# Will this change to a Trainium2 kernel pass its check?

The kernel runs 3 model parts in a row (gpt2xl, stablelm, starcoder3) on the 8 cores of one Trainium2 chip. It is written with Tile and Bass and kept as a source tree under src/, which a build step joins into one file. The check builds it, runs it in the instruction-level simulator with the race detector on, and compares the outputs with a reference. The source before the change passes.

## The change

~~~diff
--- a/src/common/exchange.py
+++ b/src/common/exchange.py
@@ -15,19 +15,21 @@
         sem = self.slot()
         inc = sum(self.cc.remote_dma_broadcast_einops(out, src, remote_sem=sem, sizes=sizes, **{kind: pattern}) for out, src in sends)
         self.cc.wait_inc(sem, inc, acquire=[out for out, _ in sends])
-    def to_rank0(self, out, src):
+    def to_rank0(self, out, *parts):
         cc, sem, m = self.cc, self.slot(), self.m
         peers = [get_cc_xor_peer_info(rank, rank) for rank in range(1, 8)]
         for arm in m.tc.SwitchCoreId([mybir.EngineType.Pool], n=256):
             rank = arm.logical % 8
             if rank:
                 peer = get_cc_xor_peer_info(arm.logical, rank, node_id_4=arm.node_id_4)
-                cc.remote_dma(out[rank], src, remote_sem=sem, pid=peer.peer_pid, routing_id=peer.peer_routing_id,
-                              dma_engine_mask=peer.peer_dma_mask)
+                for at, src in parts:
+                    cc.remote_dma(out[rank, at:at + src.shape[0]], src, remote_sem=sem, pid=peer.peer_pid,
+                                  routing_id=peer.peer_routing_id, dma_engine_mask=peer.peer_dma_mask)
             else:
                 cc.wait_entry_barrier(synchronizes=[out])
-                cc.wait_inc(sem, sum(p.peer_dma_mask.bit_count() for p in peers), acquire=[out[1:8]])
-        m.nc.sync.dma_start(out[0], src)
+                cc.wait_inc(sem, len(parts) * sum(p.peer_dma_mask.bit_count() for p in peers), acquire=[out[1:8]])
+        for at, src in parts:
+            m.nc.sync.dma_start(out[0, at:at + src.shape[0]], src)
 def opened(m, outs, sems):
     return m.tc.collective(replica_groups=CHIP, sems=sems, shared_outs=outs)
 
--- a/src/gpt2xl/config.py
+++ b/src/gpt2xl/config.py
@@ -6,11 +6,13 @@
 FF = 800
 FT = 7
 CHUNKS = [(n * 400, 400) for n in range(4)]
-OCHUNKS = [(0, 448), (448, 448), (896, 448), (1344, 256)]
-ROWS = 96
+ROWS = 112
+HALVES = (slice(0, 48), slice(64, 112))
 CUT = 7
 def place(b):
-    return (b - 2) % 6
+    return (b + 3) % 6
+def row(b):
+    return 16 * place(b) + 16 * (place(b) // 3)
 def krows(k):
     return min(128, D - 128 * k)
 def frows(f):
--- a/src/gpt2xl/exchanges.py
+++ b/src/gpt2xl/exchanges.py
@@ -1,20 +1,16 @@
 from src.gpt2xl import config as c
 def scatter_mix(m, x, half):
-    for blocks in ((0, 2), (2, 3)) if not half else ((0, 3),):
-        lo = 16 * c.place(3 * half + blocks[0])
-        hi = lo + 16 * (blocks[1] - blocks[0])
-        x.scatter("R (S a) i f -> S (i a) R f", (m.mixown[lo:hi, :, :], m.mix[half][:, blocks[0]:blocks[1], :]))
-def gather_h2(m, x):
-    for dst, src in zip(m.h2T, (m.h2own[:, 1, 0:c.CUT], m.h2own[:, 1, c.CUT:], m.h2own[:, 0])):
+    x.scatter("R (S a) i f -> S (i a) R f", (m.mixown[c.HALVES[1 - half]], m.mix[half]))
+def gather_h2(m, x, half):
+    own = m.h2own[half]
+    for dst, src in ((m.h2T[0], own[:, 0:c.CUT]), (m.h2T[1], own[:, c.CUT:])) if half else ((m.h2T[2], own),):
         x.gather("R p f -> S p R f", (dst.rearrange("p r k t -> p r (k t)"), src.rearrange("p k t -> p (k t)")))
 def scatter_part(m, x, b):
     x.scatter("R (S a) n -> S (R a) n", (m.recv[b], m.part[b % 2]))
-ROWS = ((64, (0, 1)), (0, (2, 3, 4, 5)))
 def send_y0(m, x, n):
-    lo, blocks = ROWS[n]
-    x.to_rank0(m.y0all[n], m.y0[lo:lo + 16 * len(blocks), :])
+    x.to_rank0(m.y0all[n], *(((0, m.y0[96:112, :]), (16, m.y0[0:48, :])) if n else ((0, m.y0[64:96, :]),)))
 def store_y0(m, n):
-    for i, b in enumerate(ROWS[n][1]):
+    for i, b in enumerate(((0, 1), (2, 3, 4, 5))[n]):
         m.nc.sync.dma_start(m.outs[0][128 * b:128 * b + 128, :].rearrange("(r a) n -> r a n", r=8), m.y0all[n][:, 16 * i:16 * i + 16, :],
                             cond=m.pid == 0, max_dma_last_dim=1600)
 
--- a/src/gpt2xl/finish.py
+++ b/src/gpt2xl/finish.py
@@ -4,7 +4,7 @@
 from src.gpt2xl import config as c
 ALU = mybir.AluOpType
 def run(m, s, blocks, banks, chunks, after=None):
-    lo, n = 16 * c.place(blocks[0]), 16 * len(blocks)
+    lo, n = c.row(blocks[0]), 16 * len(blocks)
     for i in range(0, len(chunks), 2):
         pair, use = chunks[i:i + 2], [banks[(i + g) % len(banks)] for g in range(2)]
         chains = [[(rows_of(m, 16 * j, n), m.recv[b][:, a:a + size]) for j, b in enumerate(blocks)] for a, size in pair]
--- a/src/gpt2xl/front.py
+++ b/src/gpt2xl/front.py
@@ -1,5 +1,6 @@
 from src.common import consts, warm
 from src.common.lines import section
+from src.gpt2xl import config as c
 from src.gpt2xl import head24, loads, norm1, pads, qkv, vectors
 ORDER = ("S0 S1 C0 S2 T0 C1 S3 T1 V0 C2 S4 T2 v0 V1 C3 S5 T3 v1 V2 C4 A0 v2 T4 C5 S6 A1 T5 C6 A2 T6 "
          "V3 v3 L V4 v4 B0 l V5 v5 B1 B2").split()
@@ -40,7 +41,7 @@
                     loads.out(m, s, centred[4], centred[5])
                     loads.mlp(m, s)
             elif step == "T6":
-                turned[b] = head24.turn(m, s, centred[b], m.xhat[0][0:96, :], m.bank[0:2], g_a)
+                turned[b] = head24.turn(m, s, centred[b], m.xhat[0][0:c.ROWS, :], m.bank[0:2], g_a)
             elif step[0] == "T":
                 turned[b], xhat_free[b] = norm1.turn(m, s, b, centred[b], g_a)
                 if b == 0:
--- a/src/gpt2xl/head24.py
+++ b/src/gpt2xl/head24.py
@@ -7,12 +7,13 @@
 ACT = mybir.ActivationFunctionType
 ALU = mybir.AluOpType
 AX = mybir.AxisListType
+N = c.ROWS
 def turn(m, s, mark, xhat, banks, cols):
     gains, biases = columns(m, 0, 13)
     ps = flip.transposes(m, s, xhat, [(128 * k, c.krows(k)) for k in range(c.KT)], banks, 8, mark)
     return flip.scaled(m, s, ps, lambda k: m.hTown[0:c.krows(k), k, :], gains, biases, cols, first=m.act)
 def project(m, s, bank, bias, *ready):
-    ps = bank.f32[0:96, 0:192]
+    ps = bank.f32[0:N, 0:192]
     mark = gemm.chain(m, s, ps, bank, [(m.hTown[:, k, :], m.w24[:, k, :]) for k in range(c.KT)], *ready)
     m.dve.wait(mark, bias)
     mark = m.dve.tick(m.nc.vector.tensor_tensor(m.qkv24, ps, m.b24, ALU.add))
@@ -20,25 +21,27 @@
     s.last(m.dve, m.qkv24, m.b24, bank.f32)
     return mark
 def split(m, s, bank, ready):
-    ps = bank.bf16[0:64, 0:192]
+    ps = bank.bf16[0:64, 0:2 * N]
     m.pe.wait(ready, *bank.freed)
     for i in range(2):
-        inst = m.nc.tensor.transpose(ps[:, 96 * i:96 * i + 96], m.qkv24[:, 64 * i:64 * i + 64], m.ident[0:96, 0:96])
+        inst = m.nc.tensor.transpose(ps[:, N * i:N * i + N], m.qkv24[:, 64 * i:64 * i + 64], m.ident[0:N, 0:N])
     mark = m.pe.tick(inst)
     s.last(m.pe, m.qkv24, m.ident, bank.f32)
-    flip.copied(m, s, m.act, m.kT24, ps[:, 96:192], mark, bank)
-    flip.copied(m, s, m.act, m.qT24[0:64, :], ps[:, 0:96], mark, bank)
+    flip.copied(m, s, m.act, m.kT24, ps[:, N:2 * N], mark, bank)
+    flip.copied(m, s, m.act, m.qT24[0:64, :], ps[:, 0:N], mark, bank)
 def gather(m, x):
     x.gather("R p t -> S p R t", (m.K24[0:64, :, :], m.kT24))
     x.gather("R p e -> S p R e", (m.V24[:, :, 0:64], m.qkv24[:, 128:192]))
 def load_tables(m, s):
-    own = np.array([128 * ((p + 2) % 6) + a for p in range(6) for a in range(16)], np.float32)
+    own = np.full(N, 1e6, np.float32)
+    for b in range(c.BLOCKS):
+        own[c.row(b):c.row(b) + 16] = 128 * b + np.arange(16)
     core = 16 * np.arange(8, dtype=np.float32)
     data = ((core[:, None] + own[None, :]).reshape(-1), (own[None, :] - core[:, None]).reshape(-1), own, core)
     keys, queries, rows, index = (m.nc.inline_tensor(t, name) for t, name in zip(data, ("t_keys", "t_queries", "t_rows", "t_core")))
-    marks = [m.stream.load(s, dst, [(dst, t[0:768][None, :].partition_broadcast(96))]) for dst, t in zip(m.tables, (keys, queries))]
-    marks.append(m.stream.load(s, m.bounds[0], [(m.bounds[0], rows[0:96][:, None])]))
-    marks.append(m.stream.load(s, m.bounds[1], [(m.bounds[1], index[bass.ds(m.pid, 1)][None, :].partition_broadcast(96))]))
+    marks = [m.stream.load(s, dst, [(dst, t[0:8 * N][None, :].partition_broadcast(N))]) for dst, t in zip(m.tables, (keys, queries))]
+    marks.append(m.stream.load(s, m.bounds[0], [(m.bounds[0], rows[0:N][:, None])]))
+    marks.append(m.stream.load(s, m.bounds[1], [(m.bounds[1], index[bass.ds(m.pid, 1)][None, :].partition_broadcast(N))]))
     return marks
 def masks(m, s, ready):
     g = m.nc.gpsimd
@@ -50,19 +53,19 @@
         m.pool.tick(g.tensor_scalar(m.masks24[i], m.tables[i], m.bounds[2 + i], NEVER, beyond, ALU.mult))
     s.last(m.pool, *m.bounds, *m.tables, *m.masks24)
 def attend(m, s, banks):
-    nc, one = m.nc, m.ident[0:96, 0:96]
+    nc, one, wide = m.nc, m.ident[0:N, 0:N], 4 * N
     marks = []
     for n in range(2):
-        ps = banks[n].f32[0:96, 0:384]
+        ps = banks[n].f32[0:N, 0:wide]
         m.pe.wait(*banks[n].freed)
         nc.tensor.matmul(ps, m.qT24, m.K24[:, 4 * n:4 * n + 4, :], start=True, stop=False)
-        m.dve.wait(m.pe.tick(nc.tensor.matmul(ps, one, m.masks24[0][:, 384 * n:384 * n + 384], start=False, stop=True)))
+        m.dve.wait(m.pe.tick(nc.tensor.matmul(ps, one, m.masks24[0][:, wide * n:wide * n + wide], start=False, stop=True)))
         marks.append(m.dve.tick(nc.vector.tensor_reduce(m.mx24[:, n:n + 1], ps, AX.X, ALU.max)))
         banks[n].freed = (marks[-1],)
     m.dve.wait(marks[-1])
     mark = m.dve.tick(nc.vector.tensor_reduce(m.negm24, m.mx24, AX.X, ALU.max, negate=True))
     s.last(m.dve, m.mx24, m.negm24, banks[0].f32, banks[1].f32)
-    row = banks[4].bf16[0:1, 512:608]
+    row = banks[4].bf16[0:1, 512:512 + N]
     m.pe.wait(mark, *banks[4].freed)
     m.act.wait(m.pe.tick(nc.tensor.transpose(row, m.negm24, one)))
     row = m.act.tick(nc.scalar.copy(m.qT24[64:65, :], row))
@@ -72,14 +75,14 @@
         bank = banks[2 + n]
         m.pe.wait(*bank.freed)
         for r in range(4):
-            nc.tensor.matmul(bank.f32[0:96, 96 * r:96 * r + 96], m.K24[:, 4 * n + r, :], m.qT24, start=not r, stop=False, skip_group_check=True)
-        mask = m.masks24[1][:, 384 * n:384 * n + 384]
-        m.act.wait(m.pe.tick(nc.tensor.matmul(bank.f32[0:96, 0:384], one, mask, start=False, stop=True, skip_group_check=True)))
+            nc.tensor.matmul(bank.f32[0:N, N * r:N * r + N], m.K24[:, 4 * n + r, :], m.qT24, start=not r, stop=False, skip_group_check=True)
+        mask = m.masks24[1][:, wide * n:wide * n + wide]
+        m.act.wait(m.pe.tick(nc.tensor.matmul(bank.f32[0:N, 0:wide], one, mask, start=False, stop=True, skip_group_check=True)))
         out = m.P24[:, 4 * n:4 * n + 4, :].rearrange("p r t -> p (r t)")
-        exps.append(m.act.tick(nc.scalar.activation(out, bank.f32[0:96, 0:384], ACT.Exp, scale=0.125)))
+        exps.append(m.act.tick(nc.scalar.activation(out, bank.f32[0:N, 0:wide], ACT.Exp, scale=0.125)))
         bank.freed = (exps[-1],)
     s.last(m.act, m.qT24, m.P24, *(b.f32 for b in banks[2:5]))
-    ps = banks[4].f32[0:96, 0:65]
+    ps = banks[4].f32[0:N, 0:65]
     m.pe.wait(*exps)
     for r in range(8):
         inst = nc.tensor.matmul(ps, m.P24[:, r, :], m.V24[:, r, :], start=r == 0, stop=r == 7)
--- a/src/gpt2xl/loads.py
+++ b/src/gpt2xl/loads.py
@@ -15,9 +15,10 @@
     return columns(m, s, m.wv, [(0, "w_v", 0, 192)])
 def head24(m, s):
     w = columns(m, s, m.w24, [(64 * i, name, 1536, 64) for i, name in enumerate(("w_q", "w_k", "w_v"))])
-    parts = [(m.xown[16 * c.place(b):16 * c.place(b) + 16, :], m.ins["gpt2xl_x"][bass.ds(m.pid * 16 + 128 * b, 16), :]) for b in range(c.BLOCKS)]
+    todo = [(c.row(b), b) for b in range(c.BLOCKS)] + [(48, 0)]
+    parts = [(m.xown[to:to + 16, :], m.ins["gpt2xl_x"][bass.ds(m.pid * 16 + 128 * b, 16), :]) for to, b in todo]
     x = m.stream.load(s, m.xown, parts)
-    parts = [(m.b24[:, 64 * i:64 * i + 64], m.ins["gpt2xl_" + name][1536:1600][None, :].partition_broadcast(96))
+    parts = [(m.b24[:, 64 * i:64 * i + 64], m.ins["gpt2xl_" + name][1536:1600][None, :].partition_broadcast(c.ROWS))
              for i, name in enumerate(("b_q", "b_k", "b_v"))]
     return w, x, m.stream.load(s, m.b24, parts)
 def out(m, s, *after):
@@ -28,7 +29,7 @@
     m.stream.load(s, m.wdn, tiled(m.wdn, w[0:768, :]))
     m.stream.load(s, m.wdn6, [(m.wdn6[32 * n:32 * n + 32, :], w[768:800, 400 * n:400 * n + 400]) for n in range(4)])
 def bias_out(m, s):
-    m.stream.load(s, m.rowb, [(m.rowb, m.ins["gpt2xl_b_o"][None, :].partition_broadcast(96))])
+    m.stream.load(s, m.rowb, [(m.rowb, m.ins["gpt2xl_b_o"][None, :].partition_broadcast(c.ROWS))])
 def bias_down(m, s):
-    m.stream.load(s, m.rowd, [(m.rowd, m.ins["gpt2xl_b_down"][None, :].partition_broadcast(96))])
+    m.stream.load(s, m.rowd, [(m.rowd, m.ins["gpt2xl_b_down"][None, :].partition_broadcast(c.ROWS))])
 
--- a/src/gpt2xl/norm2.py
+++ b/src/gpt2xl/norm2.py
@@ -4,19 +4,21 @@
 from src.gpt2xl.norm1 import columns
 ALU = mybir.AluOpType
 CUT = 900
-def run(m, s, stats_mark, banks):
-    st, mv = m.st[0][0:c.ROWS, :, :], m.mv[0][0:c.ROWS, :]
-    mark = norm.aggregate(m, s, st, mv, 4, stats_mark)
-    root, mark = norm.scales(m, s, mv, c.EPS, mark)
-    ready = [norm.centred(m, s, line, m.xhat2[:, a:b], m.xres[:, a:b], mv, one)
-             for line, a, b, one in ((m.dve, 0, CUT, root), (m.act, CUT, c.D, mark))]
-    m.pool.wait(mark)
-    pad = m.pool.tick(m.nc.gpsimd.memset(m.h2own[64:128, :, 12, :], 0.0))
-    s.last(m.pool, m.h2own)
+def pad(m, s):
+    m.pool.settle()
+    for t in m.h2own:
+        mark = m.pool.tick(m.nc.gpsimd.memset(t[64:128, 12, :], 0.0))
+    s.last(m.pool, *m.h2own)
+    return mark
+def centre(m, s, half, mark):
+    rows = c.HALVES[half]
+    st, mv, out, x = (t[rows] for t in (m.st[half], m.mv[half], m.xhat2, m.xres))
+    root, mark = norm.scales(m, s, mv, c.EPS, norm.aggregate(m, s, st, mv, 4, mark))
+    return [norm.centred(m, s, line, out[:, a:b], x[:, a:b], mv, one) for line, a, b, one in ((m.dve, 0, CUT, root), (m.act, CUT, c.D, mark))]
+def turn(m, s, half, banks, *ready):
     gains, biases = columns(m, 30, 43)
-    ps = flip.transposes(m, s, m.xhat2, [(128 * k, c.krows(k)) for k in range(c.KT)], banks, 9, *ready)
-    ps = [(t.rearrange("p (h t) -> p h t", h=2), mark, bank) for t, mark, bank in ps]
-    flip.scaled(m, s, ps, lambda k: m.h2own[0:c.krows(k), :, k, :], gains, biases, pad)
+    ps = flip.transposes(m, s, m.xhat2[c.HALVES[half]], [(128 * k, c.krows(k)) for k in range(c.KT)], banks, 7, *ready)
+    flip.scaled(m, s, ps, lambda k: m.h2own[half][0:c.krows(k), k, :], gains, biases)
 def with_bias(m, s):
     m.pool.settle()
     mark = m.pool.tick(m.nc.gpsimd.tensor_tensor(m.xres, m.xres, m.rowd, ALU.add))
--- a/src/gpt2xl/plan.py
+++ b/src/gpt2xl/plan.py
@@ -1,4 +1,4 @@
-from src.common.arena import F32
+from src.common.arena import BF16, F32
 from src.gpt2xl import config as c
 def place(m):
     p = m.arena.place
@@ -13,24 +13,24 @@
     m.xhat = [p(f"centred{i}", "F", 3072 + 3200 * i, [128, c.D]) for i in range(3)]
     m.PT = [p(f"PT{i}", "F", 7680 + 4608 * i, [128, 6, c.HALF]) for i in range(2)]
     m.mix = [p(f"mix{h}", "F", 16896 + 1536 * h, [128, 3, 192]) for h in range(2)]
-    m.mixown = p("mixown", "F", 0, [96, 8, 192])
-    m.mixT = p("mixT", "F", 4096, [128, c.KT, 96])
-    m.xhat2 = p("xhat2", "F", 7680, [96, c.D])
-    m.h2own = p("h2own", "F", 10880, [128, 2, c.KT, 48])
+    m.mixown = p("mixown", "F", 0, [c.ROWS, 8, 192])
+    m.mixT = [p(f"mixT{h}", "F", 4096 + 1248 * h, [128, c.KT, 48]) for h in range(2)]
+    m.xhat2 = p("xhat2", "F", 7680, [c.ROWS, c.D])
+    m.h2own = [p(f"h2own{h}", "F", 10880 + 1248 * h, [128, c.KT, 48]) for h in range(2)]
     m.part = [p(f"part{i}", "F", 4736 + 3200 * i, [128, c.D]) for i in range(2)]
     m.QT = [p(f"QT{h}", "G", 2304 * h, [128, c.SLOTS, c.HALF]) for h in range(2)]
     m.KTr = [p(f"KTr{h}", "G", 4608 + 2304 * h, [128, c.SLOTS, c.HALF]) for h in range(2)]
     m.V = p("V", "G", 9216, [128, c.BLOCKS, c.SLOTS, 65])
     m.hid = [p(f"hid{h}", "G", 5376 * h, [128, 6, c.HALF]) for h in range(2)]
     m.hid6 = [p(f"hid6{h}", "G", 5376 * h + 4608, [128, c.HALF]) for h in range(2)]
-    m.y0 = p("y0own", "G", 10752, [96, c.D])
-    m.xres = p("xres", "H", 0, [96, c.D], F32)
+    m.y0 = p("y0own", "G", 10752, [c.ROWS, c.D])
+    m.xres = p("xres", "H", 0, [c.ROWS, c.D], F32)
     m.wo = p("wo", "A", 0, [128, c.KT, c.D])
     m.wup = p("wup", "B", 0, [128, c.KT, c.FF])
     m.wdn = p("wdn", "B", 21504, [128, 6, c.D])
     m.wdn6 = p("wdn6", "B", 40704, [128, 400])
     m.wup6 = p("wup6", "F", 13408, [128, c.KT, 128])
-    m.rowd = p("rowd", "G", 10752, [96, c.D])
+    m.rowd = p("rowd", "G", 10752, [c.ROWS, c.D])
     m.stage1 = p("stage1", "H", 0, [26, 128])
     m.stage1b = p("stage1b", "H", 256, [3, 128])
     m.stage1c = p("stage1c", "H", 512, [33, 128])
@@ -42,21 +42,23 @@
     m.bv = p("bv", "K", 2528, [128, 192])
     last_head(m, p)
 def last_head(m, p):
-    m.xown = p("xown", "C", 0, [96, c.D])
-    m.rowb = p("rowb", "C", 3200, [96, c.D])
-    m.hTown = p("hTown", "C", 6400, [128, c.KT, 96])
-    m.b24 = p("b24", "C", 8896, [96, 192])
-    m.qkv24 = p("qkv24", "C", 9280, [96, 192])
-    m.kT24 = p("kT24", "C", 9664, [64, 96])
-    m.tables = [p(f"table{i}", "C", 9856 + 3072 * i, [96, 768], F32) for i in range(2)]
-    m.bounds = [p(f"bound{i}", "C", 16000 + 32 * i, [96, 1], F32) for i in range(4)]
-    m.masks24 = [p(f"mask24{i}", "C", 16128 + 1536 * i, [96, 768]) for i in range(2)]
-    m.K24 = p("K24", "C", 19200, [128, 8, 96])
-    m.V24 = p("V24", "C", 20736, [96, 8, 65])
-    m.qT24 = p("qT24", "C", 21792, [128, 96])
-    m.P24 = p("P24", "C", 21984, [96, 8, 96])
-    m.negm24 = p("negm24", "C", 23520, [96, 1])
-    m.mx24 = p("mx24", "C", 23552, [96, 2], F32)
-    m.rinv24 = p("rinv24", "C", 23584, [96, 1], F32)
-    m.mix24 = p("mix24", "C", 23616, [96, 64])
+    n, at = c.ROWS, 0
+    for name, shape, dtype in (
+            ("xown", [n, c.D], BF16), ("rowb", [n, c.D], BF16),
+            ("hTown", [128, c.KT, n], BF16), ("b24", [n, 192], BF16), ("qkv24", [n, 192], BF16), ("kT24", [64, n], BF16),
+            ("table0", [n, 8 * n], F32), ("table1", [n, 8 * n], F32), *((f"bound{i}", [n, 1], F32) for i in range(4)),
+            ("mask240", [n, 8 * n], BF16), ("mask241", [n, 8 * n], BF16),
+            ("mix24", [n, 64], BF16),
+            ("K24", [128, 8, n], BF16),
+            ("V24", [n, 8, 65], BF16), ("qT24", [128, n], BF16), ("P24", [n, 8, n], BF16),
+            ("negm24", [n, 1], BF16), ("mx24", [n, 2], F32), ("rinv24", [n, 1], F32)):
+        if name == "mix24":
+            at = max(at, 20480)
+        size = 4 if dtype == F32 else 2
+        for d in shape[1:]:
+            size *= d
+        setattr(m, name, p(name, "C", at, shape, dtype))
+        at += (size + 31) // 32 * 32
+    m.tables, m.masks24 = [m.table0, m.table1], [m.mask240, m.mask241]
+    m.bounds = [m.bound0, m.bound1, m.bound2, m.bound3]
 
--- a/src/gpt2xl/project.py
+++ b/src/gpt2xl/project.py
@@ -6,31 +6,30 @@
     m.pool.settle()
     m.pool.tick(m.nc.gpsimd.tensor_tensor(m.xres, m.xown, m.rowb, ALU.add))
     s.last(m.pool, m.xres, m.xown, m.rowb)
-def turned(m, s, banks):
-    nc, n = m.nc, c.ROWS
-    pad = m.dve.tick(nc.vector.memset(m.mixT[64:128, 12, :], 0.0))
-    s.last(m.dve, m.mixT)
-    flat = m.mixown.rearrange("p r f -> p (r f)")
+def turned(m, s, half, banks):
+    nc, rows, out, n = m.nc, c.HALVES[half], m.mixT[half], 48
+    pad = m.dve.tick(nc.vector.memset(out[64:128, 12, :], 0.0))
+    s.last(m.dve, out)
+    flat = m.mixown[rows].rearrange("p r f -> p (r f)")
     ps = flip.transposes(m, s, flat, [(128 * k, 128) for k in range(12)], banks, 8)
     last = banks[1].bf16[0:64, 4 * n:5 * n]
-    mark = m.pe.tick(nc.tensor.transpose(last, m.mix24, m.ident[0:n, 0:n]))
+    mark = m.pe.tick(nc.tensor.transpose(last, m.mix24[rows], m.ident[rows, rows]))
     s.last(m.pe, m.mix24, banks[1].f32)
-    a = flip.copied(m, s, m.dve, m.mixT[:, 0:8, :], banks[0].bf16[:, 0:8 * n].rearrange("p (k t) -> p k t", t=n), ps[0][1], banks[0])
-    b = flip.copied(m, s, m.act, m.mixT[:, 8:12, :], banks[1].bf16[:, 0:4 * n].rearrange("p (k t) -> p k t", t=n), mark, banks[1])
-    b = flip.copied(m, s, m.act, m.mixT[0:64, 12, :], last, mark, banks[1])
+    a = flip.copied(m, s, m.dve, out[:, 0:8, :], banks[0].bf16[:, 0:8 * n].rearrange("p (k t) -> p k t", t=n), ps[0][1], banks[0])
+    b = flip.copied(m, s, m.act, out[:, 8:12, :], banks[1].bf16[:, 0:4 * n].rearrange("p (k t) -> p k t", t=n), mark, banks[1])
+    b = flip.copied(m, s, m.act, out[0:64, 12, :], last, mark, banks[1])
     return a, b, pad
-def multiply(m, s, ready, banks):
-    nc = m.nc
-    for n, (a, size) in enumerate(c.OCHUNKS):
-        bank = banks[n]
-        ps = bank.f32[0:c.ROWS, 0:size]
-        pairs = [(m.mixT[:, k, :], m.wo[:, k, a:a + size]) for k in range(c.KT)]
-        m.dve.wait(gemm.chain(m, s, ps, bank, pairs, *ready))
-        mark = m.dve.tick(nc.vector.tensor_tensor(m.xres[:, a:a + size], ps, m.xres[:, a:a + size], ALU.add))
-        bank.freed = (mark,)
-        s.last(m.dve, bank.f32)
+def multiply(m, s, half, n, banks, *ready):
+    rows, pair = c.HALVES[half], c.CHUNKS[2 * n:2 * n + 2]
+    chains = [[(m.mixT[half][:, k, :], m.wo[:, k, a:a + size]) for k in range(c.KT)] for a, size in pair]
+    outs, read = gemm.beside(m, s, 48, 400, banks, chains, *ready)
+    m.dve.wait(read)
+    for g, (a, size) in enumerate(pair):
+        x = m.xres[rows, a:a + size]
+        mark = m.dve.tick(m.nc.vector.tensor_tensor(x, outs[g], x, ALU.add))
+        banks[g].freed = (mark,)
         m.dve.wait(mark)
-        mark = m.dve.tick(nc.vector.bn_stats(m.st[0][0:c.ROWS, n, :], m.xres[:, a:a + size]))
-    s.last(m.dve, m.xres, m.st[0])
+        mark = m.dve.tick(m.nc.vector.bn_stats(m.st[half][rows, 2 * n + g, :], x))
+    s.last(m.dve, m.xres, m.st[half], *(b.f32 for b in banks))
     return mark
 
--- a/src/schedule.py
+++ b/src/schedule.py
@@ -24,7 +24,7 @@
     front.start(m)
     vectors.first(m)
     consts.make(m)
-    scratch = m.mixT.rearrange("p k t -> p (k t)")
+    scratch = m.mixT[0].rearrange("p k t -> p (k t)")
     consts.pick(m, scratch[:, 0:128].rearrange("p (r a) -> p r a", r=8))
     constants3.pick8(m, scratch[:, 128:192].rearrange("p (r a) -> p r a", r=8))
     constants3.make(m)
@@ -44,21 +44,32 @@
     with section(m, "head24") as s:
         head24.attend(m, s, m.bank[0:5])
 def gpt2xl_middle(m, x):
-    with section(m, "project") as s:
-        mixT = project.turned(m, s, m.bank[0:2])
+    with section(m, "project1") as s:
+        pad = norm2.pad(m, s)
+        one = project.turned(m, s, 1, m.bank[0:2])
         keys3.load(m, s, m.Kn, "k_past", m.pe.mark())
-        hidden2.gate_weights(m, s)
         pads.repeated(m, s)
-        mark = project.multiply(m, s, mixT, m.bank[2:6])
-        norm2.run(m, s, mark, m.bank[6:8] + m.bank[0:2])
-    exchanges.gather_h2(m, x)
-    with section(m, "keys") as s:
+        project.multiply(m, s, 1, 0, m.bank[2:4], *one)
+        zero = project.turned(m, s, 0, m.bank[6:8])
+        mark = project.multiply(m, s, 1, 1, m.bank[4:6])
+        ready = norm2.centre(m, s, 1, mark)
+        project.multiply(m, s, 0, 0, m.bank[0:2], *zero)
+        mark = project.multiply(m, s, 0, 1, m.bank[2:4])
+        norm2.turn(m, s, 1, m.bank[6:8], *ready, pad)
+    exchanges.gather_h2(m, x, 1)
+    with section(m, "project0") as s:
+        ready = norm2.centre(m, s, 0, mark)
+        keys3.turn(m, s, m.bank[0:4], range(7))
+        norm2.turn(m, s, 0, m.bank[6:8], *ready)
+        keys3.turn(m, s, m.bank[0:4], range(7, 9))
         norm2.with_bias(m, s)
-        keys3.turn(m, s, m.bank[2:6])
+    exchanges.gather_h2(m, x, 0)
 def gpt2xl_up(m):
     def loads_of_the_next(mark):
-        weights(m, s, [(m.wd2, "stablelm_w_down")], mark)
+        m.sp.wait(mark)
+        hidden2.gate_weights(m, s)
         hidden2.up_weights(m, s)
+        weights(m, s, [(m.wd2, "stablelm_w_down")])
         down2.load_selectors(m, s)
     with section(m, "up1") as s:
         up.run(m, s, 1, m.bank[0:4], ((0, 1, 2, 3), (4, 5, 6)), loads_of_the_next)
@@ -85,7 +96,7 @@
     exchanges.send_y0(m, x, 0)
 def ahead(m, x):
     low, high = m.bank[0:4], m.bank[4:8]
-    block(m, x, 5, high)
+    block(m, x, 2, high)
     with section(m, "ahead") as s:
         ready = ahead2.hidden(m, s, m.bank[0:3], lambda mark: project3.load(m, s, mark))
         first = ahead2.down(m, s, 0, (m.bank[3], m.bank[4]), ready)
@@ -95,9 +106,9 @@
     with section(m, "ahead_b") as s:
         second(s)
     enter3.gather_parts(m, x, 1)
-    block(m, x, 2, low, lambda s: (enter3.selectors(m, s), down2.select(m, s, m.hid2, slice(64, 192))))
-    block(m, x, 3, high)
-    block(m, x, 4, low)
+    block(m, x, 3, low, lambda s: (enter3.selectors(m, s), down2.select(m, s, m.hid2, slice(64, 192))))
+    block(m, x, 4, high)
+    block(m, x, 5, low)
     m.todo.add(hidden2.units(m, m.bank[5:8]) + down2.units(m, (m.bank[7], m.bank[5], m.bank[6])))
 def starcoder3_enter(m, x):
     with section(m, "rows3") as s:
@@ -115,7 +126,8 @@
     project3.scatter(m, x)
     down2.scatter_a(m, x)
     with section(m, "finish_b") as s:
-        finish.run(m, s, (2, 3, 4, 5), m.bank[0:4], c1.CHUNKS)
+        finish.run(m, s, (3, 4, 5), m.bank[0:4], c1.CHUNKS)
+        finish.run(m, s, (2,), m.bank[0:4], c1.CHUNKS)
         m.todo.fill(s)
     exchanges.send_y0(m, x, 1)
     with section(m, "backlog") as s:
@@ -169,7 +181,7 @@
         consts.turned(m, s, m.stage1c, m.cols1, 30, 33, m.bank[6])
         consts.turned(m, s, m.stage2, m.cols2, 0, 32, m.bank[7])
         constants3.gains(m, s, m.bank[5])
-    phase(m, 5, [m.mixown, m.K24, m.V24], gpt2xl_attention)
+    phase(m, 4, [m.mixown, m.K24, m.V24], gpt2xl_attention)
     phase(m, 3, m.h2T, gpt2xl_middle)
     gpt2xl_up(m)
     phase(m, 5, [*m.recv[0:2], m.h1A, m.h1B, m.y0all[0]], gpt2xl_down)
--- a/src/stablelm/down.py
+++ b/src/stablelm/down.py
@@ -49,7 +49,7 @@
              for g in range(4)]
     bank.freed = tuple(marks)
 def send(m, x):
-    x.to_rank0(m.y1all, m.y1)
+    x.to_rank0(m.y1all, (0, m.y1))
 def store(m):
     for to, n, src in ((0, 8, m.y1all[:, 0:8, :]), (64, 16, m.y1all[4:8, 8:24, :]), (128, 16, m.y1all[0:4, 8:24, :])):
         m.nc.sync.dma_start(m.outs[1][to:to + 64, :].rearrange("(r a) n -> r a n", a=n), src, cond=m.pid == 0, max_dma_last_dim=2048)
--- a/src/starcoder3/keys.py
+++ b/src/starcoder3/keys.py
@@ -4,9 +4,10 @@
     src = m.ins["starcoder3_" + name].rearrange("t g (p j) e -> p g t (j e)", j=c.NJ)
     parts = [(dst[:, 3 * g:3 * g + 3, :, :].rearrange("p t j e -> p t (j e)"), src[:, g, :, :]) for g in range(2)]
     return m.stream.load(s, dst, parts, *after)
-def turn(m, s, banks):
+def turn(m, s, banks, portions=range(9), *ready):
     flat, out = (t.rearrange("p a j e -> p (a j) e") for t in (m.Kn, m.KT3))
-    for n in range(9):
+    m.pe.wait(*ready)
+    for n in portions:
         bank, w = banks[n % len(banks)], min(8, 66 - 8 * n)
         m.pe.wait(*bank.freed)
         for i in range(w):
~~~

## Review

The change widens ROWS from 96 to 112, splits projection and norm2 into halves, moves tiles in zone C, and splits mixT and h2own in zone F. Which source files exist under src/?

~~~text
$ wc -l src/*
    1 src/NAME
    1 src/__init__.py
  206 src/build.py
    1 src/common/__init__.py
   36 src/common/arena.py
   15 src/common/backlog.py
   41 src/common/consts.py
   32 src/common/exchange.py
   46 src/common/flip.py
   48 src/common/gemm.py
   48 src/common/lines.py
   38 src/common/norm.py
   21 src/common/stream.py
   19 src/common/tables.py
    7 src/common/warm.py
    1 src/gpt2xl/__init__.py
   29 src/gpt2xl/attention.py
   17 src/gpt2xl/config.py
   17 src/gpt2xl/down.py
   19 src/gpt2xl/exchanges.py
   20 src/gpt2xl/finish.py
   63 src/gpt2xl/front.py
   90 src/gpt2xl/head24.py
   33 src/gpt2xl/loads.py
   21 src/gpt2xl/norm1.py
   24 src/gpt2xl/norm2.py
   35 src/gpt2xl/pads.py
   61 src/gpt2xl/plan.py
   35 src/gpt2xl/project.py
   35 src/gpt2xl/qkv.py
   81 src/gpt2xl/scores.py
   34 src/gpt2xl/up.py
   35 src/gpt2xl/vectors.py
   30 src/main.py
  177 src/schedule.py
    1 src/stablelm/__init__.py
   40 src/stablelm/ahead.py
   12 src/stablelm/config.py
   55 src/stablelm/down.py
   40 src/stablelm/enter.py
   32 src/stablelm/hidden.py
   26 src/stablelm/plan.py
    1 src/starcoder3/__init__.py
   11 src/starcoder3/config.py
   30 src/starcoder3/constants.py
   73 src/starcoder3/enter.py
   17 src/starcoder3/keys.py
   17 src/starcoder3/output.py
   59 src/starcoder3/plan.py
   24 src/starcoder3/project.py
   43 src/starcoder3/rotary.py
   65 src/starcoder3/scores.py
   26 src/starcoder3/values.py
 1989 total
~~~

The listing shows all files; the diff shows the phase calls in src/schedule.py. What order of sections and exchanges does src/schedule.py set around gpt2xl_middle?

~~~text
$ cat -n src/schedule.py | sed -n '1,80p'
1	from concourse import mybir
2	from src.common import consts, exchange, warm
3	from src.common.lines import section
4	from src.common.stream import tiled
5	from src.gpt2xl import attention, down, exchanges, finish, front, head24, loads, norm2, pads, project, up, vectors
6	from src.gpt2xl import config as c1
7	from src.stablelm import ahead as ahead2
8	from src.stablelm import config as c2
9	from src.stablelm import down as down2
10	from src.stablelm import enter as enter2
11	from src.stablelm import hidden as hidden2
12	from src.starcoder3 import constants as constants3
13	from src.starcoder3 import enter as enter3
14	from src.starcoder3 import keys as keys3
15	from src.starcoder3 import output as output3
16	from src.starcoder3 import project as project3
17	from src.starcoder3 import rotary as rotary3
18	from src.starcoder3 import scores as scores3
19	from src.starcoder3 import values as values3
20	def weights(m, s, names, *after):
21	    for dst, name in names:
22	        m.stream.load(s, dst, tiled(dst, m.ins[name]), *after)
23	def prologue(m):
24	    front.start(m)
25	    vectors.first(m)
26	    consts.make(m)
27	    scratch = m.mixT.rearrange("p k t -> p (k t)")
28	    consts.pick(m, scratch[:, 0:128].rearrange("p (r a) -> p r a", r=8))
29	    constants3.pick8(m, scratch[:, 128:192].rearrange("p (r a) -> p r a", r=8))
30	    constants3.make(m)
31	    pads.first(m)
32	def gpt2xl_attention(m, x):
33	    head24.gather(m, x)
34	    state = ({}, {}, {})
35	    attention.run_a(m, state)
36	    exchanges.scatter_mix(m, x, 0)
37	    attention.run_b(m, state)
38	    exchanges.scatter_mix(m, x, 1)
39	    with section(m, "own") as s:
40	        project.residual(m, s)
41	        constants3.signed_sine(m, s)
42	    with section(m, "b_down") as s:
43	        loads.bias_down(m, s)
44	    with section(m, "head24") as s:
45	        head24.attend(m, s, m.bank[0:5])
46	def gpt2xl_middle(m, x):
47	    with section(m, "project") as s:
48	        mixT = project.turned(m, s, m.bank[0:2])
49	        keys3.load(m, s, m.Kn, "k_past", m.pe.mark())
50	        hidden2.gate_weights(m, s)
51	        pads.repeated(m, s)
52	        mark = project.multiply(m, s, mixT, m.bank[2:6])
53	        norm2.run(m, s, mark, m.bank[6:8] + m.bank[0:2])
54	    exchanges.gather_h2(m, x)
55	    with section(m, "keys") as s:
56	        norm2.with_bias(m, s)
57	        keys3.turn(m, s, m.bank[2:6])
58	def gpt2xl_up(m):
59	    def loads_of_the_next(mark):
60	        weights(m, s, [(m.wd2, "stablelm_w_down")], mark)
61	        hidden2.up_weights(m, s)
62	        down2.load_selectors(m, s)
63	    with section(m, "up1") as s:
64	        up.run(m, s, 1, m.bank[0:4], ((0, 1, 2, 3), (4, 5, 6)), loads_of_the_next)
65	def block(m, x, b, banks, before=None):
66	    with section(m, f"down{b}") as s:
67	        if before:
68	            before(s)
69	        down.run(m, s, b, banks)
70	    exchanges.scatter_part(m, x, b)
71	def gpt2xl_down(m, x):
72	    low, high = m.bank[0:4], m.bank[4:8]
73	    block(m, x, 0, high)
74	    block(m, x, 1, low)
75	    with section(m, "up0") as s:
76	        up.run(m, s, 0, high, [(f,) for f in range(3)])
77	        mark = finish.run(m, s, (0, 1), low, c2.STATS, enter2.statistics(m, s))
78	        centred = enter2.centre(m, s, mark)
79	        down2.residual(m, s, centred[0])
80	        down2.select(m, s, m.hidA, slice(0, 64))
~~~

The first listing shows that src/schedule.py has 177 lines. What do the last lines of src/schedule.py show about phases and section order?

~~~text
$ cat -n src/schedule.py | sed -n '159,177p'
159	def phase(m, sems, outs, *stages):
160	    with exchange.opened(m, outs, sems) as cc:
161	        x = exchange.Phase(m, cc)
162	        for stage in stages:
163	            stage(m, x)
164	        assert x.used == sems, x.used
165	def run(m):
166	    prologue(m)
167	    front.run(m)
168	    with section(m, "vectors") as s:
169	        consts.turned(m, s, m.stage1c, m.cols1, 30, 33, m.bank[6])
170	        consts.turned(m, s, m.stage2, m.cols2, 0, 32, m.bank[7])
171	        constants3.gains(m, s, m.bank[5])
172	    phase(m, 5, [m.mixown, m.K24, m.V24], gpt2xl_attention)
173	    phase(m, 3, m.h2T, gpt2xl_middle)
174	    gpt2xl_up(m)
175	    phase(m, 5, [*m.recv[0:2], m.h1A, m.h1B, m.y0all[0]], gpt2xl_down)
176	    phase(m, 15, [*m.recv[2:6], m.p16, m.p8, m.q72, m.kn, m.vn, m.mixall, m.recvA, m.recvB, m.y0all[1], m.y1all, m.y2],
177	          ahead, lambda m, x: starcoder3_attend(m, x, *starcoder3_enter(m, x)), starcoder3_leave)
~~~

The schedule reads showed sections; section is imported from src/common/lines.py (schedule.py line 3). How do section, settle, last, tick and wait order accesses across engines?

~~~text
$ cat -n src/common/lines.py | sed -n '1,48p'
1	from contextlib import contextmanager
2	class Line:
3	    def __init__(self, m, name, engine, step=1):
4	        self.name, self.e, self.sem, self.step = name, engine, m.tc.alloc_semaphore("line_" + name), step
5	        self.n, self.seen, self.part = 0, {}, None
6	    def tick(self, inst):
7	        inst.then_inc(self.sem, self.step)
8	        self.n += self.step
9	        return self, self.n, self.part
10	    def wait(self, *marks):
11	        for mark in marks:
12	            if mark is None or mark[2] != self.part or self.seen.get(mark[0].name, 0) >= mark[1]:
13	                continue
14	            self.seen[mark[0].name] = mark[1]
15	            self.e.wait_ge(mark[0].sem, mark[1])
16	    def mark(self):
17	        return self, self.n, self.part
18	    def settle(self):
19	        self.wait(self.mark())
20	class Section:
21	    def __init__(self, m, serial):
22	        self.m, self.ends, self.serial = m, {}, serial
23	    def last(self, line, *tensors):
24	        for t in tensors:
25	            name = t.tensor.name
26	            self.ends.setdefault(name, [self.m.arena.whole[name], {}])[1][line.name] = (line, line.n)
27	    def fill(self, done):
28	        for t, by in self.ends.values():
29	            for line, n in by.values():
30	                done.setdefault((line.sem, n), []).append(t)
31	        for line in self.m.lines:
32	            if line.n:
33	                done.setdefault((line.sem, line.n), [])
34	@contextmanager
35	def section(m, name):
36	    done, s = {}, Section(m, m.sections)
37	    m.sections += 1
38	    for line in m.lines:
39	        line.n, line.seen, line.part = 0, {}, s.serial
40	    with m.tc.tile_critical(name=name, done=done):
41	        yield s
42	        s.fill(done)
43	def make(m):
44	    nc = m.nc
45	    m.sections = 0
46	    m.pe, m.act, m.dve, m.pool, m.sp = (
47	        Line(m, n, e) for n, e in (("pe", nc.tensor), ("act", nc.scalar), ("dve", nc.vector), ("pool", nc.gpsimd), ("sp", nc.sync)))
48	    m.lines = [m.pe, m.act, m.dve, m.pool, m.sp]
~~~

The change now transposes rows 64 to 112. Which identity slice does flip.transposes in src/common/flip.py take, and does it follow the source partition?

~~~text
$ cat -n src/common/flip.py | sed -n '1,46p'
1	from concourse import mybir
2	ALU = mybir.AluOpType
3	ACT = mybir.ActivationFunctionType
4	def transposes(m, s, src, tiles, banks, split, *ready):
5	    n, lo, out = src.shape[0], src.start_partition(), []
6	    m.pe.wait(*ready)
7	    for i, (a, r) in enumerate(tiles):
8	        bank, at = (banks[0], i) if i < split else (banks[1], i - split)
9	        if not at:
10	            m.pe.wait(*bank.freed)
11	        ps = bank.bf16[0:r, at * n:(at + 1) * n]
12	        inst = m.nc.tensor.transpose(ps, src[:, a:a + r], m.ident[lo:lo + n, lo:lo + n])
13	        out.append([ps, None, bank])
14	        if i + 1 in (split, len(tiles)):
15	            mark = m.pe.tick(inst)
16	            s.last(m.pe, bank.f32)
17	            for o in out:
18	                o[1] = o[1] or mark
19	    s.last(m.pe, src, m.ident)
20	    return out
21	def scaled(m, s, flipped, dst, gains, biases, *free, first=None, handed=0):
22	    first = first or m.dve
23	    other = m.act if first is m.dve else m.dve
24	    split = next(k for k, (_, _, bank) in enumerate(flipped) if bank is not flipped[0][2])
25	    end = len(flipped) - handed
26	    marks = {}
27	    for line, tiles in ((other, range(split, end)), (first, range(split)), (first, range(end, len(flipped)))):
28	        for k in tiles:
29	            ps, mark, bank = flipped[k]
30	            r, out = ps.shape[0], dst(k)
31	            line.wait(mark, *free, *(bank.freed if k == end else ()))
32	            if line is m.dve:
33	                inst = m.nc.vector.tensor_scalar(out, ps, gains(k, r), biases(k, r), ALU.mult, ALU.add)
34	            else:
35	                inst = m.nc.scalar.activation(out, ps, ACT.Identity, bias=biases(k, r), scale=gains(k, r))
36	        if tiles:
37	            marks[line.name] = line.tick(inst)
38	            bank.freed = (*(bank.freed if tiles[0] == end else ()), marks[line.name])
39	            s.last(line, bank.f32, out, gains(k, r), biases(k, r))
40	    return tuple(marks.values())
41	def copied(m, s, line, dst, ps, mark, bank, *free):
42	    line.wait(mark, *free)
43	    mark = line.tick(m.nc.vector.tensor_copy(dst, ps) if line is m.dve else m.nc.scalar.copy(dst, ps))
44	    bank.freed = (mark,)
45	    s.last(line, dst, bank.f32)
46	    return mark
~~~

The change calls norm.aggregate, scales and centred on slices starting at partition 64. Which helper tiles do these functions in src/common/norm.py use, and at what partition?

~~~text
$ cat -n src/common/norm.py | sed -n '1,38p'
1	from concourse import mybir
2	ALU = mybir.AluOpType
3	ACT = mybir.ActivationFunctionType
4	def stats(m, s, src, chunks, st, mv, ready, again=0):
5	    nc, n = m.nc, len(chunks)
6	    m.dve.wait(*ready)
7	    for i, (a, size) in enumerate(chunks):
8	        mark = m.dve.tick(nc.vector.bn_stats(st[:, i, :], src[:, a:a + size]))
9	    return aggregate(m, s, st, mv, n, mark, again)
10	def aggregate(m, s, st, mv, n, mark, again=0):
11	    nc = m.nc
12	    m.dve.wait(mark)
13	    if again:
14	        m.dve.wait(m.dve.tick(nc.vector.tensor_copy(st[:, n:n + again, :], st[:, 0:again, :])))
15	    mark = m.dve.tick(nc.vector.bn_aggr(mv[:, 0:2], st[:, 0:n + again, :]))
16	    s.last(m.dve, st, mv)
17	    return mark
18	def scales(m, s, mv, eps, mark, bias=True):
19	    g, lo, n = m.nc.gpsimd, mv.start_partition(), mv.shape[0]
20	    m.dve.wait(mark)
21	    m.pool.wait(m.dve.tick(m.nc.vector.tensor_scalar(mv[:, 1:2], mv[:, 1:2], eps, None, ALU.add)))
22	    m.pool.settle()
23	    root = m.pool.tick(g.tensor_tensor(mv[:, 2:3], mv[:, 1:2], m.minus_half[lo:lo + n, :], ALU.pow))
24	    s.last(m.dve, mv)
25	    if bias:
26	        m.pool.wait(root)
27	        mark = m.pool.tick(g.tensor_scalar(mv[:, 3:4], mv[:, 0:1], mv[:, 2:3], -1.0, ALU.mult, ALU.mult))
28	    s.last(m.pool, mv, m.minus_half)
29	    return root, mark
30	def centred(m, s, line, out, src, mv, *ready):
31	    line.wait(*ready)
32	    if line is m.act:
33	        inst = m.nc.scalar.activation(out, src, ACT.Identity, bias=mv[:, 3:4], scale=mv[:, 2:3])
34	    else:
35	        inst = m.nc.vector.tensor_scalar(out, src, mv[:, 0:1], mv[:, 2:3], ALU.subtract, ALU.mult)
36	    mark = line.tick(inst)
37	    s.last(line, out, src, mv)
38	    return mark
~~~

Flip and norm follow the source partition. The schedule shows exchanges with counted slots in each phase. What does src/common/exchange.py wait for in scatter, gather and to_rank0, and how are slots and increments counted?

~~~text
$ cat -n src/common/exchange.py | sed -n '1,32p'
1	from concourse import mybir
2	from concourse.replica_groups import get_cc_xor_peer_info
3	CHIP = [list(range(8))]
4	class Phase:
5	    def __init__(self, m, cc):
6	        self.m, self.cc, self.used = m, cc, 0
7	    def slot(self):
8	        self.used += 1
9	        return self.cc.sems[self.used - 1]
10	    def gather(self, pattern, *sends, **sizes):
11	        self._send("repeat", pattern, sends, sizes)
12	    def scatter(self, pattern, *sends, **sizes):
13	        self._send("rearrange", pattern, sends, sizes)
14	    def _send(self, kind, pattern, sends, sizes):
15	        sem = self.slot()
16	        inc = sum(self.cc.remote_dma_broadcast_einops(out, src, remote_sem=sem, sizes=sizes, **{kind: pattern}) for out, src in sends)
17	        self.cc.wait_inc(sem, inc, acquire=[out for out, _ in sends])
18	    def to_rank0(self, out, src):
19	        cc, sem, m = self.cc, self.slot(), self.m
20	        peers = [get_cc_xor_peer_info(rank, rank) for rank in range(1, 8)]
21	        for arm in m.tc.SwitchCoreId([mybir.EngineType.Pool], n=256):
22	            rank = arm.logical % 8
23	            if rank:
24	                peer = get_cc_xor_peer_info(arm.logical, rank, node_id_4=arm.node_id_4)
25	                cc.remote_dma(out[rank], src, remote_sem=sem, pid=peer.peer_pid, routing_id=peer.peer_routing_id,
26	                              dma_engine_mask=peer.peer_dma_mask)
27	            else:
28	                cc.wait_entry_barrier(synchronizes=[out])
29	                cc.wait_inc(sem, sum(p.peer_dma_mask.bit_count() for p in peers), acquire=[out[1:8]])
30	        m.nc.sync.dma_start(out[0], src)
31	def opened(m, outs, sems):
32	    return m.tc.collective(replica_groups=CHIP, sems=sems, shared_outs=outs)
~~~

xown now has 112 rows. What do the unchanged lines of head24.py do with the bounds, tables and NEVER?

~~~text
$ cat -n src/gpt2xl/head24.py | sed -n '1,80p'
1	import numpy as np
2	from concourse import bass, mybir
3	from src.common import flip, gemm
4	from src.common.consts import NEVER
5	from src.gpt2xl import config as c
6	from src.gpt2xl.norm1 import columns
7	ACT = mybir.ActivationFunctionType
8	ALU = mybir.AluOpType
9	AX = mybir.AxisListType
10	def turn(m, s, mark, xhat, banks, cols):
11	    gains, biases = columns(m, 0, 13)
12	    ps = flip.transposes(m, s, xhat, [(128 * k, c.krows(k)) for k in range(c.KT)], banks, 8, mark)
13	    return flip.scaled(m, s, ps, lambda k: m.hTown[0:c.krows(k), k, :], gains, biases, cols, first=m.act)
14	def project(m, s, bank, bias, *ready):
15	    ps = bank.f32[0:96, 0:192]
16	    mark = gemm.chain(m, s, ps, bank, [(m.hTown[:, k, :], m.w24[:, k, :]) for k in range(c.KT)], *ready)
17	    m.dve.wait(mark, bias)
18	    mark = m.dve.tick(m.nc.vector.tensor_tensor(m.qkv24, ps, m.b24, ALU.add))
19	    bank.freed = (mark,)
20	    s.last(m.dve, m.qkv24, m.b24, bank.f32)
21	    return mark
22	def split(m, s, bank, ready):
23	    ps = bank.bf16[0:64, 0:192]
24	    m.pe.wait(ready, *bank.freed)
25	    for i in range(2):
26	        inst = m.nc.tensor.transpose(ps[:, 96 * i:96 * i + 96], m.qkv24[:, 64 * i:64 * i + 64], m.ident[0:96, 0:96])
27	    mark = m.pe.tick(inst)
28	    s.last(m.pe, m.qkv24, m.ident, bank.f32)
29	    flip.copied(m, s, m.act, m.kT24, ps[:, 96:192], mark, bank)
30	    flip.copied(m, s, m.act, m.qT24[0:64, :], ps[:, 0:96], mark, bank)
31	def gather(m, x):
32	    x.gather("R p t -> S p R t", (m.K24[0:64, :, :], m.kT24))
33	    x.gather("R p e -> S p R e", (m.V24[:, :, 0:64], m.qkv24[:, 128:192]))
34	def load_tables(m, s):
35	    own = np.array([128 * ((p + 2) % 6) + a for p in range(6) for a in range(16)], np.float32)
36	    core = 16 * np.arange(8, dtype=np.float32)
37	    data = ((core[:, None] + own[None, :]).reshape(-1), (own[None, :] - core[:, None]).reshape(-1), own, core)
38	    keys, queries, rows, index = (m.nc.inline_tensor(t, name) for t, name in zip(data, ("t_keys", "t_queries", "t_rows", "t_core")))
39	    marks = [m.stream.load(s, dst, [(dst, t[0:768][None, :].partition_broadcast(96))]) for dst, t in zip(m.tables, (keys, queries))]
40	    marks.append(m.stream.load(s, m.bounds[0], [(m.bounds[0], rows[0:96][:, None])]))
41	    marks.append(m.stream.load(s, m.bounds[1], [(m.bounds[1], index[bass.ds(m.pid, 1)][None, :].partition_broadcast(96))]))
42	    return marks
43	def masks(m, s, ready):
44	    g = m.nc.gpsimd
45	    m.pool.wait(*ready)
46	    for i, (op, beyond) in enumerate(((ALU.add, ALU.is_gt), (ALU.subtract, ALU.is_lt))):
47	        m.pool.settle()
48	        m.pool.tick(g.tensor_tensor(m.bounds[2 + i], m.bounds[0], m.bounds[1], op))
49	        m.pool.settle()
50	        m.pool.tick(g.tensor_scalar(m.masks24[i], m.tables[i], m.bounds[2 + i], NEVER, beyond, ALU.mult))
51	    s.last(m.pool, *m.bounds, *m.tables, *m.masks24)
52	def attend(m, s, banks):
53	    nc, one = m.nc, m.ident[0:96, 0:96]
54	    marks = []
55	    for n in range(2):
56	        ps = banks[n].f32[0:96, 0:384]
57	        m.pe.wait(*banks[n].freed)
58	        nc.tensor.matmul(ps, m.qT24, m.K24[:, 4 * n:4 * n + 4, :], start=True, stop=False)
59	        m.dve.wait(m.pe.tick(nc.tensor.matmul(ps, one, m.masks24[0][:, 384 * n:384 * n + 384], start=False, stop=True)))
60	        marks.append(m.dve.tick(nc.vector.tensor_reduce(m.mx24[:, n:n + 1], ps, AX.X, ALU.max)))
61	        banks[n].freed = (marks[-1],)
62	    m.dve.wait(marks[-1])
63	    mark = m.dve.tick(nc.vector.tensor_reduce(m.negm24, m.mx24, AX.X, ALU.max, negate=True))
64	    s.last(m.dve, m.mx24, m.negm24, banks[0].f32, banks[1].f32)
65	    row = banks[4].bf16[0:1, 512:608]
66	    m.pe.wait(mark, *banks[4].freed)
67	    m.act.wait(m.pe.tick(nc.tensor.transpose(row, m.negm24, one)))
68	    row = m.act.tick(nc.scalar.copy(m.qT24[64:65, :], row))
69	    exps = []
70	    m.pe.wait(row)
71	    for n in range(2):
72	        bank = banks[2 + n]
73	        m.pe.wait(*bank.freed)
74	        for r in range(4):
75	            nc.tensor.matmul(bank.f32[0:96, 96 * r:96 * r + 96], m.K24[:, 4 * n + r, :], m.qT24, start=not r, stop=False, skip_group_check=True)
76	        mask = m.masks24[1][:, 384 * n:384 * n + 384]
77	        m.act.wait(m.pe.tick(nc.tensor.matmul(bank.f32[0:96, 0:384], one, mask, start=False, stop=True, skip_group_check=True)))
78	        out = m.P24[:, 4 * n:4 * n + 4, :].rearrange("p r t -> p (r t)")
79	        exps.append(m.act.tick(nc.scalar.activation(out, bank.f32[0:96, 0:384], ACT.Exp, scale=0.125)))
80	        bank.freed = (exps[-1],)
~~~

With the diff's 1e6 entries, head24 lines 46 to 50 mask the dummy keys for the real queries. The diff also puts norm2.with_bias in the same section as centre of half 0. Does with_bias make Pool wait for the DVE and ACT reads of xres?

~~~text
$ cat -n src/gpt2xl/norm2.py | sed -n '1,24p'
1	from concourse import mybir
2	from src.common import flip, norm
3	from src.gpt2xl import config as c
4	from src.gpt2xl.norm1 import columns
5	ALU = mybir.AluOpType
6	CUT = 900
7	def run(m, s, stats_mark, banks):
8	    st, mv = m.st[0][0:c.ROWS, :, :], m.mv[0][0:c.ROWS, :]
9	    mark = norm.aggregate(m, s, st, mv, 4, stats_mark)
10	    root, mark = norm.scales(m, s, mv, c.EPS, mark)
11	    ready = [norm.centred(m, s, line, m.xhat2[:, a:b], m.xres[:, a:b], mv, one)
12	             for line, a, b, one in ((m.dve, 0, CUT, root), (m.act, CUT, c.D, mark))]
13	    m.pool.wait(mark)
14	    pad = m.pool.tick(m.nc.gpsimd.memset(m.h2own[64:128, :, 12, :], 0.0))
15	    s.last(m.pool, m.h2own)
16	    gains, biases = columns(m, 30, 43)
17	    ps = flip.transposes(m, s, m.xhat2, [(128 * k, c.krows(k)) for k in range(c.KT)], banks, 9, *ready)
18	    ps = [(t.rearrange("p (h t) -> p h t", h=2), mark, bank) for t, mark, bank in ps]
19	    flip.scaled(m, s, ps, lambda k: m.h2own[0:c.krows(k), :, k, :], gains, biases, pad)
20	def with_bias(m, s):
21	    m.pool.settle()
22	    mark = m.pool.tick(m.nc.gpsimd.tensor_tensor(m.xres, m.xres, m.rowd, ALU.add))
23	    s.last(m.pool, m.xres, m.rowd)
24	    return mark
~~~

In the new project0 section keys3.turn stands between centre and with_bias, so a Pool wait inside it could order the write of xres. Does src/starcoder3/keys.py make Pool wait for DVE or ACT anywhere?

~~~text
$ cat -n src/starcoder3/keys.py | sed -n '1,17p'
1	from src.common import flip
2	from src.starcoder3 import config as c
3	def load(m, s, dst, name, *after):
4	    src = m.ins["starcoder3_" + name].rearrange("t g (p j) e -> p g t (j e)", j=c.NJ)
5	    parts = [(dst[:, 3 * g:3 * g + 3, :, :].rearrange("p t j e -> p t (j e)"), src[:, g, :, :]) for g in range(2)]
6	    return m.stream.load(s, dst, parts, *after)
7	def turn(m, s, banks):
8	    flat, out = (t.rearrange("p a j e -> p (a j) e") for t in (m.Kn, m.KT3))
9	    for n in range(9):
10	        bank, w = banks[n % len(banks)], min(8, 66 - 8 * n)
11	        m.pe.wait(*bank.freed)
12	        for i in range(w):
13	            inst = m.nc.tensor.transpose(bank.bf16[:, 128 * i:128 * i + 128], flat[:, 8 * n + i, :], m.ident)
14	        mark = m.pe.tick(inst)
15	        s.last(m.pe, bank.f32, m.Kn, m.ident)
16	        dst = out[:, 8 * n:8 * n + w, :].rearrange("p a e -> p (a e)")
17	        flip.copied(m, s, (m.dve, m.act)[n % 2], dst, bank.bf16[:, 0:128 * w], mark, bank)
~~~

norm2 lines 20 to 24 and keys lines 7 to 17 give Pool no wait on DVE or ACT. Do the docs say who orders accesses inside a tile_critical section, which section in src/common/lines.py uses?

~~~text
$ grep -rnE 'tile_critical|critical section' docs
(library or docs, not printed)
~~~

By the docs, Tile does not make one instruction of a tile_critical body wait for another of the same body. Among its own instructions project0 therefore relies on its own marks, and none that was read makes Pool wait for the DVE and ACT reads of xres before with_bias rewrites it. Does the check report this data race?

## Verdict

1. The change splits projection and norm2 into halves and widens the rows to 112. It also puts norm2.with_bias into section project0, together with norm2.centre of half 0.
2. Before, norm2.run read xres in section project and with_bias stood in section keys. The s.last entries in norm.centred (norm.py line 37) put DVE's and ACT's counts for xres into the done table of section project (lines.py lines 23 to 30).
3. Now, in project0, centre(0) lets DVE read xres[0:48, 0:900] and ACT read xres[0:48, 900:1600]. norm.scales (norm.py lines 18 to 29) gives DVE the mark root and ACT the mark of Pool's mv[:, 3:4] write.
4. with_bias (norm2.py lines 20 to 24) then rewrites all of xres on Pool after m.pool.settle(), which waits for Pool's own last mark. That is the mark ACT waits for. flip.py lines 4 to 46 and keys.py lines 7 to 17 contain no Pool wait, and Tile adds none between instructions of the same critical section. The write is unordered with both reads: this hazard fires.
5. Closed: the tiles of last_head end at 26272 without overlap; h2own1 ends at 10880 + 2 x 1248 = 13376, below wup6 at 13408; slots are 2 + 1 + 1 = 4 and 1 + 1 + 1 = 3; flip.py line 12 and norm.py line 23 follow the source partition; dummy keys are masked for the real queries (head24.py lines 46 to 50).
6. Open: the increment rule of remote_dma with two sends; likely it holds.

Forecast: data race.

## The check

~~~text
tile_stack_gpt2xl_stablelm_starcoder3.py: 46 modules, 1846 lines
E   concourse.bass_interp.WorkerRaceCondition: Worker process crashed during simulation: 2 (exit code 1), 3 (exit code 1), 5 (exit code 1), 8 (exit code 1)
E   Worker 2 raised bass_rust.RaceCondition: Single-core race (core 1)
E   WRITE(timed_kernel/xres_150) without proper synchronization with prior op READ(timed_kernel/xres_150) which is DVE instruction #176, but this WRITE is only synchronized with DVE instructions through #175.
E   Prior Instruction I-1840 : DVE TensorScalarPtr wait:S[line_pe]>=118 out=[dt.bfloat16@timed_kernel/xhat2_135_set:[[1600, 48], [1, 900]]] in=[dt.float32@timed_kernel/xres_150_set:[[1600, 48], [1, 900]], dt.float32@timed_kernel/mv0_162_set:[[4, 48], [1, 1]], dt.float32@timed_kernel/mv0_162_set+2:[[4, 48], [1, 1]]] op0=AluOpType.subtract reverse0=False op1=AluOpType.mult reverse1=False apply_transpose=False is_tensor_scalar_addr=False is_scalar_tensor_tensor=False is_tensor_tensor_scan=False negate_second_output=False  update:S[line_dve]++1 layer=timed_kernel
E   Current Instruction I-1961 :  PL TensorTensor wait:S[line_pe]>=118 out=[dt.float32@timed_kernel/xres_150_set:[[1600, 112], [1, 1600]]] in=[dt.float32@timed_kernel/xres_150_set:[[1600, 112], [1, 1600]], dt.bfloat16@timed_kernel/rowd_156_set:[[1600, 112], [1, 1600]]] op=AluOpType.add  update:S[line_pool]++1 layer=timed_kernel
E   Prior READ AP: PhysicalAccessPattern(ap=[[1600, 48], [1, 900]], offset=0, dtype=dt.float32, dynamic_ap_info=None, memref='timed_kernel/xres_150', memsetref='timed_kernel/xres_150_set', shape_register=None, bass_ap=None)
E   Current WRITE AP: PhysicalAccessPattern(ap=[[1600, 112], [1, 1600]], offset=0, dtype=dt.float32, dynamic_ap_info=None, memref='timed_kernel/xres_150', memsetref='timed_kernel/xres_150_set', shape_register=None, bass_ap=None)
E   Shadow view of prior READ:1096
E   Shadow view of current WRITE:799
E   Prior Instruction Traceback:
E     File "test_sim_stack_gpt2xl_stablelm_starcoder3.py", line 1161, in test_tile_stack_gpt2xl_stablelm_starcoder3
E       _rtest()
E     File "test_sim_stack_gpt2xl_stablelm_starcoder3.py", line 867, in test_tile_stack_gpt2xl_stablelm_starcoder3
E       _ret = tile_stack_gpt2xl_stablelm_starcoder3_kernel(tc, ins, outs)
E     File "src/main.py:30, in tile_stack_gpt2xl_stablelm_starcoder3_kernel
E       schedule__run(m)
E     File "src/schedule.py:185, in schedule__run
E       schedule__phase(m, 3, m.h2T, schedule__gpt2xl_middle)
E     File "src/schedule.py:175, in schedule__phase
E       stage(m, x)
E     File "src/schedule.py:61, in schedule__gpt2xl_middle
E       ready = gpt2xl_norm2__centre(m, s, 0, mark)
E     File "src/gpt2xl/norm2.py:17, in gpt2xl_norm2__centre
E       return [common_norm__centred(m, s, line, out[:, a:b], x[:, a:b], mv, one) for line, a, b, one in ((m.dve, 0, gpt2xl_norm2__CUT, root), (m.act, gpt2xl_norm2__CUT, gpt2xl_config__D, mark))]
E     File "src/common/norm.py:35, in common_norm__centred
E       inst = m.nc.vector.tensor_scalar(out, src, mv[:, 0:1], mv[:, 2:3], common_norm__ALU.subtract, common_norm__ALU.mult)
E   Current Instruction Traceback:
E     File "test_sim_stack_gpt2xl_stablelm_starcoder3.py", line 1161, in test_tile_stack_gpt2xl_stablelm_starcoder3
E       _rtest()
E     File "test_sim_stack_gpt2xl_stablelm_starcoder3.py", line 867, in test_tile_stack_gpt2xl_stablelm_starcoder3
E       _ret = tile_stack_gpt2xl_stablelm_starcoder3_kernel(tc, ins, outs)
E     File "src/main.py:30, in tile_stack_gpt2xl_stablelm_starcoder3_kernel
E       schedule__run(m)
E     File "src/schedule.py:185, in schedule__run
E       schedule__phase(m, 3, m.h2T, schedule__gpt2xl_middle)
E     File "src/schedule.py:175, in schedule__phase
E       stage(m, x)
E     File "src/schedule.py:65, in schedule__gpt2xl_middle
E       gpt2xl_norm2__with_bias(m, s)
E     File "src/gpt2xl/norm2.py:24, in gpt2xl_norm2__with_bias
E       mark = m.pool.tick(m.nc.gpsimd.tensor_tensor(m.xres, m.xres, m.rowd, gpt2xl_norm2__ALU.add))
E   caused by RuntimeError: in instruction I-1961: OpDebugInfo(OpDebugInfoData { op_name: None, tensorizer_id: None, filename: Some("tile_stack_gpt2xl_stablelm_starcoder3.py"), lineno: Some(866), bass_funcname: Some("gpt2xl_norm2__with_bias"), kernel_name: Some("test_tile_stack_gpt2xl_stablelm_starcoder3:timed_kernel"), 
E   (The other workers' errors are in this exception's `raised`, and on stderr.)
1 failed
~~~

## Finding the cause

The check reported that race: Pool's TensorTensor from with_bias writes xres, synchronised with DVE only through #175, while the read by DVE #176 comes from centre(0). Which lines of the changed src define and call with_bias and centre, and which hold their marks?

~~~text
$ grep -rnE 'with_bias|ready = norm2|norm2\.|def centre|return \[norm|keys3\.turn|m\.pool\.settle' src
src/starcoder3/enter.py:44:def centre(m, s, mark, bank):
src/schedule.py:48:        pad = norm2.pad(m, s)
src/schedule.py:55:        ready = norm2.centre(m, s, 1, mark)
src/schedule.py:58:        norm2.turn(m, s, 1, m.bank[6:8], *ready, pad)
src/schedule.py:61:        ready = norm2.centre(m, s, 0, mark)
src/schedule.py:62:        keys3.turn(m, s, m.bank[0:4], range(7))
src/schedule.py:63:        norm2.turn(m, s, 0, m.bank[6:8], *ready)
src/schedule.py:64:        keys3.turn(m, s, m.bank[0:4], range(7, 9))
src/schedule.py:65:        norm2.with_bias(m, s)
src/common/norm.py:22:    m.pool.settle()
src/common/norm.py:30:def centred(m, s, line, out, src, mv, *ready):
src/gpt2xl/norm1.py:9:def centre(m, s, b, scaled, xhat_free):
src/gpt2xl/norm2.py:8:    m.pool.settle()
src/gpt2xl/norm2.py:13:def centre(m, s, half, mark):
src/gpt2xl/norm2.py:17:    return [norm.centred(m, s, line, out[:, a:b], x[:, a:b], mv, one) for line, a, b, one in ((m.dve, 0, CUT, root), (m.act, CUT, c.D, mark))]
src/gpt2xl/norm2.py:22:def with_bias(m, s):
src/gpt2xl/norm2.py:23:    m.pool.settle()
src/gpt2xl/project.py:6:    m.pool.settle()
src/gpt2xl/head24.py:50:        m.pool.settle()
src/gpt2xl/head24.py:52:        m.pool.settle()
src/gpt2xl/pads.py:7:    m.pool.settle()
src/gpt2xl/pads.py:10:    m.pool.settle()
src/gpt2xl/pads.py:13:    m.pool.settle()
src/gpt2xl/pads.py:18:    m.pool.settle()
src/gpt2xl/pads.py:21:    m.pool.settle()
src/gpt2xl/pads.py:23:    m.pool.settle()
src/gpt2xl/pads.py:27:    m.pool.settle()
src/gpt2xl/pads.py:32:    m.pool.settle()
src/stablelm/enter.py:13:def centre(m, s, mark):
~~~

The check's traceback named gpt2xl_middle as the caller of both accesses, so the patch needs its exact text. What are the lines of section project0 in the changed src/schedule.py?

~~~text
$ cat -n src/schedule.py | sed -n '44,76p'
44	    with section(m, "head24") as s:
45	        head24.attend(m, s, m.bank[0:5])
46	def gpt2xl_middle(m, x):
47	    with section(m, "project1") as s:
48	        pad = norm2.pad(m, s)
49	        one = project.turned(m, s, 1, m.bank[0:2])
50	        keys3.load(m, s, m.Kn, "k_past", m.pe.mark())
51	        pads.repeated(m, s)
52	        project.multiply(m, s, 1, 0, m.bank[2:4], *one)
53	        zero = project.turned(m, s, 0, m.bank[6:8])
54	        mark = project.multiply(m, s, 1, 1, m.bank[4:6])
55	        ready = norm2.centre(m, s, 1, mark)
56	        project.multiply(m, s, 0, 0, m.bank[0:2], *zero)
57	        mark = project.multiply(m, s, 0, 1, m.bank[2:4])
58	        norm2.turn(m, s, 1, m.bank[6:8], *ready, pad)
59	    exchanges.gather_h2(m, x, 1)
60	    with section(m, "project0") as s:
61	        ready = norm2.centre(m, s, 0, mark)
62	        keys3.turn(m, s, m.bank[0:4], range(7))
63	        norm2.turn(m, s, 0, m.bank[6:8], *ready)
64	        keys3.turn(m, s, m.bank[0:4], range(7, 9))
65	        norm2.with_bias(m, s)
66	    exchanges.gather_h2(m, x, 0)
67	def gpt2xl_up(m):
68	    def loads_of_the_next(mark):
69	        m.sp.wait(mark)
70	        hidden2.gate_weights(m, s)
71	        hidden2.up_weights(m, s)
72	        weights(m, s, [(m.wd2, "stablelm_w_down")])
73	        down2.load_selectors(m, s)
74	    with section(m, "up1") as s:
75	        up.run(m, s, 1, m.bank[0:4], ((0, 1, 2, 3), (4, 5, 6)), loads_of_the_next)
76	def block(m, x, b, banks, before=None):
~~~

The check's traceback named norm2.py line 24 for the write and line 17 for the read. Does the changed src/gpt2xl/norm2.py return both the DVE and ACT marks from centre?

~~~text
$ cat -n src/gpt2xl/norm2.py | sed -n '1,26p'
1	from concourse import mybir
2	from src.common import flip, norm
3	from src.gpt2xl import config as c
4	from src.gpt2xl.norm1 import columns
5	ALU = mybir.AluOpType
6	CUT = 900
7	def pad(m, s):
8	    m.pool.settle()
9	    for t in m.h2own:
10	        mark = m.pool.tick(m.nc.gpsimd.memset(t[64:128, 12, :], 0.0))
11	    s.last(m.pool, *m.h2own)
12	    return mark
13	def centre(m, s, half, mark):
14	    rows = c.HALVES[half]
15	    st, mv, out, x = (t[rows] for t in (m.st[half], m.mv[half], m.xhat2, m.xres))
16	    root, mark = norm.scales(m, s, mv, c.EPS, norm.aggregate(m, s, st, mv, 4, mark))
17	    return [norm.centred(m, s, line, out[:, a:b], x[:, a:b], mv, one) for line, a, b, one in ((m.dve, 0, CUT, root), (m.act, CUT, c.D, mark))]
18	def turn(m, s, half, banks, *ready):
19	    gains, biases = columns(m, 30, 43)
20	    ps = flip.transposes(m, s, m.xhat2[c.HALVES[half]], [(128 * k, c.krows(k)) for k in range(c.KT)], banks, 7, *ready)
21	    flip.scaled(m, s, ps, lambda k: m.h2own[half][0:c.krows(k), k, :], gains, biases)
22	def with_bias(m, s):
23	    m.pool.settle()
24	    mark = m.pool.tick(m.nc.gpsimd.tensor_tensor(m.xres, m.xres, m.rowd, ALU.add))
25	    s.last(m.pool, m.xres, m.rowd)
26	    return mark
~~~

The read showed that centre in norm2.py line 17 returns both the DVE and the ACT mark, and schedule.py line 61 keeps them as ready without giving them to with_bias. Does the kernel pass the check once Pool waits for both marks before it writes xres?

The message names xres: Pool's TensorTensor I-1961 from with_bias (norm2.py line 24) writes it, synchronised with DVE only through #175, while DVE #176 (I-1840, from norm2.py line 17 and norm.py line 35) reads xres[0:48, 0:900]. In schedule.py line 61, centre(0) starts the reads on DVE and ACT; at line 65 with_bias writes all 112 rows after m.pool.settle(). Pool's last earlier tick in this section is in norm.scales and does not wait for those reads. Tile adds no wait between two instructions of the same tile_critical body. The change set this off by placing the with_bias line in section project0 beside centre(0); the old code had norm2.run and with_bias in two sections. ACT's read of columns 900 to 1600 lacks the same wait.

~~~diff
--- a/src/gpt2xl/norm2.py
+++ b/src/gpt2xl/norm2.py
@@ -19,7 +19,8 @@
     gains, biases = columns(m, 30, 43)
     ps = flip.transposes(m, s, m.xhat2[c.HALVES[half]], [(128 * k, c.krows(k)) for k in range(c.KT)], banks, 7, *ready)
     flip.scaled(m, s, ps, lambda k: m.h2own[half][0:c.krows(k), k, :], gains, biases)
-def with_bias(m, s):
+def with_bias(m, s, *ready):
+    m.pool.wait(*ready)
     m.pool.settle()
     mark = m.pool.tick(m.nc.gpsimd.tensor_tensor(m.xres, m.xres, m.rowd, ALU.add))
     s.last(m.pool, m.xres, m.rowd)
--- a/src/schedule.py
+++ b/src/schedule.py
@@ -62,7 +62,7 @@
         keys3.turn(m, s, m.bank[0:4], range(7))
         norm2.turn(m, s, 0, m.bank[6:8], *ready)
         keys3.turn(m, s, m.bank[0:4], range(7, 9))
-        norm2.with_bias(m, s)
+        norm2.with_bias(m, s, *ready)
     exchanges.gather_h2(m, x, 0)
 def gpt2xl_up(m):
     def loads_of_the_next(mark):
~~~

Pool now waits for the DVE and ACT marks of centre(0), so the report on xres should go. Both marks come from instructions traced earlier in project0 that do not wait for with_bias, so no cycle of waits is expected. The check likely passes; the increments of the doubled sends remain the least certain part.

~~~text
tile_stack_gpt2xl_stablelm_starcoder3.py: 46 modules, 1847 lines
Relative error of output 0 in the simulator: 3.959e-03
Relative error of output 1 in the simulator: 5.808e-03
Relative error of output 2 in the simulator: 6.412e-03
1 passed
~~~

The fix was run again with one part left out at a time (lines of the changed kernel):
- src/gpt2xl/norm2.py:22: needed; without it: E   TypeError: gpt2xl_norm2__with_bias() takes 2 positional arguments but 4 were given
- src/schedule.py:65: needed; without it: E   concourse.bass_interp.WorkerRaceCondition: Worker process crashed during simulation: 2 (exit code 1), 3 (exit code 1), 6 (exit code 1), 7 (exit code 1)

## Why

In src/schedule.py the change put norm2.with_bias into section project0, behind norm2.centre of half 0. There Pool rewrote all 112 rows of xres after m.pool.settle(), a wait on Pool's own mark, with no wait on the marks of centre's reads. The check raised RaceCondition on xres: the write was synchronized with DVE through #175, while DVE's read of xres[0:48, 0:900] was #176. Once Pool waited for centre's DVE and ACT marks, the check passed; with the schedule.py part left out, WorkerRaceCondition came back. Both marks were added together, so the runs do not isolate ACT's read.

In these versions, with_bias's write of xres held when each centring read stood in an earlier section or had its mark awaited by Pool, and raced when half 0's reads shared its section with their marks not awaited.

Read before the verdict: src/schedule.py:1-80, src/schedule.py:159-177, src/common/lines.py:1-48, src/common/flip.py:1-46, src/common/norm.py:1-38, src/common/exchange.py:1-32, src/gpt2xl/head24.py:1-80, src/gpt2xl/norm2.py:1-24, src/starcoder3/keys.py:1-17.
